# Will this change to a Trainium2 kernel pass its check?

The kernel runs 3 model parts in a row (ast, owsm, falcon3) on the 8 cores of one Trainium2 chip. It is written with Tile and Bass and kept as a source tree under src/, which a build step joins into one file. The check builds it, runs it in the instruction-level simulator with the race detector on, and compares the outputs with a reference. The source before the change passes.

## The change

~~~diff
--- a/src/ast/config.py
+++ b/src/ast/config.py
@@ -1,6 +1,7 @@
 LAYERS, D, KT, FF = 2, 768, 6, 3072
 Q, HALF = 320, 40
 Q_TILES = ((0, 107), (107, 107), (214, 106))
+LOADS = [("a0up4", "a1qkv"), ("a1up5", "in3")]
 EXCHANGES = ["gather_a0", "scatter_a0", "gather_a1", "scatter_a1", "y0"]
 TURN_BANKS, OUT_BANKS, BACK_BANKS, UP_BANKS, BIAS_BANK, WARM_BANK = (4, 5), (0, 1), (4, 5), (2, 3, 6, 7), 7, 6
 WARM_NORM, WARM_GATHER, WARM_SCATTER, WARM_FEED = 12, (8, 12), 8, 7
--- a/src/ast/layer.py
+++ b/src/ast/layer.py
@@ -1,10 +1,13 @@
 from src.ast import attend, feed, norm, output, project
+from src.ast.config import LOADS
 def run(s, l, x, after, others):
     got = norm.attention(s, l, x, after)
+    s.stream.allow(LOADS[l][0], got)
     others[0]()
     folded, biases = project.prepare(s, l)
     ready = project.keys_and_queries(s, l, got, folded, biases)
     arrived = attend.run(s, l, ready, project.relay(s, got))
+    s.stream.allow(LOADS[l][1], arrived)
     others[1]()
     out = output.run(s, l, arrived)
     return feed.run(s, l, out, others[2])
--- a/src/common/attention.py
+++ b/src/common/attention.py
@@ -78,13 +78,13 @@
         return done
     def run(self, hooks):
         n = len(self.tiles)
-        for t in range(n + 2):
+        for t in range(n + 3):
             if t < n:
                 self.scores(t)
             if t in hooks:
                 hooks[t]()
-            if 0 <= t - 1 < n:
-                self.turn(t - 1)
             if 0 <= t - 2 < n:
-                self.mix(t - 2)
+                self.turn(t - 2)
+            if 0 <= t - 3 < n:
+                self.mix(t - 3)
 
--- a/src/common/hidden.py
+++ b/src/common/hidden.py
@@ -1,5 +1,6 @@
 from src.common.arena import T
 def open_bank(s, bank, bias, lo, tiles, pick, n=T):
+    s.pe.wait(s.rows.ready())
     s.free.take(s.pe, of=[bank])
     for j in range(tiles):
         s.nc.tensor.matmul(s.a.bank(bank, tiles * n)[:, n * j:n * j + n], s.rows.row(bias, lo + 128 * j, 128), pick(lo + 128 * j), start=j == 0, stop=False, skip_group_check=True)
--- a/src/common/setup.py
+++ b/src/common/setup.py
@@ -9,7 +9,7 @@
     nc, a, ins = s.nc, s.a, s.ins
     x = Loads(s.tc, "x")
     x.start(nc.sync.dma_start(out=a["y_bf"][0:T, 0:768], in_=ins["ast_x"][:, :]))
-    s.stream.run(1)
+    s.stream.allow("a0qkv")
     s.table("natural_log_exp")
     for c, eps in ((norm.EPS, 1e-5), (norm.EPS6, 1e-6)):
         s.act.wait(s.dve.step(nc.vector.memset(a["stats"][:, c:c + 1], eps)))
@@ -18,7 +18,6 @@
     s.cols = [Columns(s, s.act, 0, ast_plan.columns(ins), ast_plan.BIAS16)]
     s.qrows = Rows(s, "qrows", s.sp, ast_plan.projection_rows(ins) + owsm_plan.projection_rows(ins), consts.fill(s, s.dve, "qrows"))
     s.rows = Rows(s, "rows", s.sp, ast_plan.rows(ins) + owsm_plan.rows(ins), consts.fill(s, s.pool, "rows"))
-    s.stream.run()
     return [x.all()]
 def rest(s):
     nc, a, ins = s.nc, s.a, s.ins
--- a/src/common/stream.py
+++ b/src/common/stream.py
@@ -1,7 +1,6 @@
 from src.common import arena
 from src.common.order import Loads
-LANES = 4
-SHORT = 256
+LANES = 3
 class Piece:
     def __init__(self, name, shape, parts):
         self.name, self.shape, self.parts = name, shape, parts
@@ -11,7 +10,7 @@
         self.nc, self.sp, self.pe, self.touch, self.pieces = tc.nc, sp, pe, touch, pieces
         self.lanes = [Loads(tc, f"lane{i}") for i in range(LANES)]
         self.index = {p.name: i for i, p in enumerate(pieces)}
-        self.next, self.used, self.tile, self.landed = 0, [], {}, {}
+        self.next, self.limit, self.gates, self.used, self.tile, self.landed = 0, 0, {}, [], {}, {}
         at, live = arena.RING, []
         for i, p in enumerate(pieces):
             if at + p.bytes > arena.END:
@@ -19,16 +18,17 @@
             p.at, at = at, at + p.bytes
             p.need = max((j + 1 for j, q in live if q.at < p.at + p.bytes and p.at < q.at + q.bytes), default=0)
             live = [(j, q) for j, q in live if j >= p.need] + [(i, p)]
-    def run(self, n=None):
-        end = len(self.pieces) if n is None else self.next + n
-        while self.next < end and self.pieces[self.next].need <= len(self.used):
+    def allow(self, last, *marks):
+        self.gates[self.limit] = marks
+        self.limit = self.index[last] + 1
+        self.run()
+    def run(self):
+        while self.next < self.limit and self.pieces[self.next].need <= len(self.used):
             p, lane = self.pieces[self.next], self.lanes[self.next % LANES]
-            self.sp.wait(lane.all(), *self.used[p.need - 1:p.need] if p.need else ())
+            self.sp.wait(lane.all(), *self.gates.pop(self.next, ()), *self.used[p.need - 1:p.need] if p.need else ())
             t = self.tile[p.name] = self.touch(self.nc.alloc_sbuf_tensor_at("w_" + p.name, p.shape, arena.BF, offset=p.at))
             for where, src in p.parts:
-                for at in range(0, src.shape[-1], SHORT):
-                    c = slice(at, min(at + SHORT, src.shape[-1]))
-                    lane.start(self.nc.sync.dma_start(out=t[where][..., c], in_=src[..., c]))
+                lane.start(self.nc.sync.dma_start(out=t[where], in_=src))
             self.landed[p.name] = lane.all()
             self.next += 1
     def get(self, name, *lines):
--- a/src/common/tokens.py
+++ b/src/common/tokens.py
@@ -4,6 +4,7 @@
 class Product:
     def __init__(self, s, banks, back, tiles, bias):
         self.s, self.nc, self.banks, self.back, self.half = s, s.nc, banks, back, tiles // 2
+        s.pe.wait(s.rows.ready())
         s.free.take(s.pe, of=banks)
         for m in range(tiles):
             self.matmul(m, s.rows.row(bias, 128 * m, 128), s.rows.pick(bias, T), start=m % self.half == 0)
--- a/src/common/warm.py
+++ b/src/common/warm.py
@@ -1,8 +1,8 @@
 def keep(s, bank, n):
     s.free.take(s.pe, of=[bank])
-    s.pe.wait(s.rows.ready())
-    rows = s.a["rows"]
+    s.pe.wait(s.qrows.ready())
+    rows = s.a["qrows"]
     for _ in range(n):
-        mm = s.nc.tensor.matmul(s.a.bank(bank, 512), rows[:, 0:128], rows[:, 512:1024], start=True, stop=True)
+        mm = s.nc.tensor.matmul(s.a.bank(bank, 512), rows[:, 0:128], rows[:, 0:512], start=True, stop=True)
     s.pe.step(mm)
 
--- a/src/owsm/config.py
+++ b/src/owsm/config.py
@@ -1,6 +1,7 @@
 D, KT, XT = 1024, 8, 6
 TAPS, MERGE_TAPS = 5, 3
 WIN, EDGE = 82, 3
+LOADS = ("oqkv", "merge1", "up1")
 EXCHANGES = ["gather_o", "edges", "scatter_o"]
 TURN_BANKS, UNIT_BANKS, GATE_BANKS, UNIT_TURN_BANKS, BIAS_BANK = (4, 5), (2, 3), (0, 1), (6, 7), 7
 CONV_BANKS, LOC_BANKS, ATT_BANKS, MERGE_BANKS = (0, 1), (2, 3), (4, 5), ((6, 7), (0, 1))
--- a/src/owsm/layer.py
+++ b/src/owsm/layer.py
@@ -1,6 +1,9 @@
 from src.owsm import attend, edges, local, merge, mlp, norm, output, project, unit
+from src.owsm.config import LOADS
 def attention(s, after, clean, y0):
+    s.stream.allow(LOADS[0], *after)
     got, hloc = norm.run(s, after)
+    s.stream.allow(LOADS[1], got)
     x_ready = norm.residual(s, after)
     folded, biases = project.prepare(s)
     cleared = project.clear(s)
@@ -14,6 +17,7 @@
     s.dve.wait(clean, s.toeplitz)
     extended = []
     arrived = attend.run(s, ready, relayed, {6: lambda: extended.append(edges.extend(s, edges_got))})
+    s.stream.allow(LOADS[2], arrived)
     y0.arrive()
     return arrived, extended[0], x_ready
 def branches(s, arrived, extended, x_ready, taps):
--- a/src/schedule.py
+++ b/src/schedule.py
@@ -72,6 +72,7 @@
             mark = owsm_layer.branches(s, *marks, made)
         with section(s, "hidden", [y1.done()]):
             got = falcon_norm.send(s, mark)
+            s.stream.allow("fdown3", got)
             y1.send([got])
             res = down.residual(s, y1.rows, y1.got)
             hid = hidden.run(s, falcon_norm.gain(s, got))
~~~

## Review

The diff changes weight streaming (gates through allow, three lanes), attention turn offsets, row waits, and the warm source tile. This look asks how the old stream places pieces, waits for lanes and touches tiles.

~~~text
$ cat -n src/common/stream.py | sed -n '1,40p'
1	from src.common import arena
2	from src.common.order import Loads
3	LANES = 4
4	SHORT = 256
5	class Piece:
6	    def __init__(self, name, shape, parts):
7	        self.name, self.shape, self.parts = name, shape, parts
8	        self.bytes = arena.size(shape, arena.BF)
9	class Stream:
10	    def __init__(self, tc, sp, pe, touch, pieces):
11	        self.nc, self.sp, self.pe, self.touch, self.pieces = tc.nc, sp, pe, touch, pieces
12	        self.lanes = [Loads(tc, f"lane{i}") for i in range(LANES)]
13	        self.index = {p.name: i for i, p in enumerate(pieces)}
14	        self.next, self.used, self.tile, self.landed = 0, [], {}, {}
15	        at, live = arena.RING, []
16	        for i, p in enumerate(pieces):
17	            if at + p.bytes > arena.END:
18	                at = arena.RING
19	            p.at, at = at, at + p.bytes
20	            p.need = max((j + 1 for j, q in live if q.at < p.at + p.bytes and p.at < q.at + q.bytes), default=0)
21	            live = [(j, q) for j, q in live if j >= p.need] + [(i, p)]
22	    def run(self, n=None):
23	        end = len(self.pieces) if n is None else self.next + n
24	        while self.next < end and self.pieces[self.next].need <= len(self.used):
25	            p, lane = self.pieces[self.next], self.lanes[self.next % LANES]
26	            self.sp.wait(lane.all(), *self.used[p.need - 1:p.need] if p.need else ())
27	            t = self.tile[p.name] = self.touch(self.nc.alloc_sbuf_tensor_at("w_" + p.name, p.shape, arena.BF, offset=p.at))
28	            for where, src in p.parts:
29	                for at in range(0, src.shape[-1], SHORT):
30	                    c = slice(at, min(at + SHORT, src.shape[-1]))
31	                    lane.start(self.nc.sync.dma_start(out=t[where][..., c], in_=src[..., c]))
32	            self.landed[p.name] = lane.all()
33	            self.next += 1
34	    def get(self, name, *lines):
35	        for line in lines or (self.pe,):
36	            line.wait(self.landed[name])
37	        return self.touch(self.tile[name])
38	    def done(self, name, mark):
39	        self.used += [mark] * (self.index[name] + 1 - len(self.used))
40	        self.run()
~~~

The change edits src/schedule.py near its line 75. This look asks in which order sections run and which engine objects the stream uses.

~~~text
$ cat -n src/schedule.py | sed -n '1,80p'
1	from src.ast import config as ast_config
2	from src.ast import layer as ast_layer
3	from src.ast import plan as ast_plan
4	from src.common import setup
5	from src.common.arena import BF, T
6	from src.common.exchange import CORES, Exchange
7	from src.common.section import section
8	from src.common.state import State
9	from src.common.stream import Stream
10	from src.falcon3 import config as falcon_config
11	from src.falcon3 import down, hidden
12	from src.falcon3 import norm as falcon_norm
13	from src.falcon3 import plan as falcon_plan
14	from src.owsm import config as owsm_config
15	from src.owsm import edges
16	from src.owsm import layer as owsm_layer
17	from src.owsm import plan as owsm_plan
18	from src.owsm import positions
19	from src.owsm import taps
20	class Result:
21	    def __init__(self, s, name, width):
22	        self.s, self.name, self.width = s, name, width
23	        self.rows, self.home = s.nc.dram_tensor(name, [640, width], BF), s.tc.alloc_semaphore(name + "_home")
24	    def send(self, after):
25	        self.got, gone = self.s.exchange.gather(self.name, self.rows[:, :], self.s.a["y_bf"][0:T, 0:self.width], "R t d -> S (R t) d", after)
26	        self.s.free.give("y_bf", gone)
27	    def arrive(self):
28	        self.s.pool.wait(self.got)
29	        self.s.nc.gpsimd.drain().then_inc(self.home, 1)
30	    def done(self):
31	        return self.home, 1, [self.rows[:, :]]
32	    def store(self, out):
33	        for i in range(2):
34	            c = slice(self.width // 2 * i, self.width // 2 * (i + 1))
35	            self.s.nc.sync.dma_start(out=out[:, c], in_=self.rows[:, c])
36	def ast(s):
37	    marks, x = setup.begin(s), s.a["y_bf"][0:T, 0:768]
38	    clean, made, hankel = [], [], []
39	    def columns():
40	        for i, c in enumerate(s.cols[1:]):
41	            c.turn(s.ident, ast_config.TURN_BANKS[i])
42	        clean.append(edges.clear(s))
43	    def diagonals(l):
44	        if l == 0:
45	            hankel.append(positions.load(s))
46	        made.append(taps.build(s, l, ast_config.LAYERS))
47	    def bias():
48	        s.toeplitz = positions.flip(s, hankel[0])
49	    def nothing():
50	        pass
51	    for l in range(ast_config.LAYERS):
52	        others = [bias if l else lambda: setup.rest(s), nothing if l else columns, lambda: diagonals(l)]
53	        marks = ast_layer.run(s, l, x, marks, others)
54	        x = s.a["x"][0:T, 0:768]
55	    return marks, made[-1], clean[0]
56	def run(tc, ins, outs):
57	    s = State(tc, ins, outs)
58	    nc, a = s.nc, s.a
59	    y0, y1 = Result(s, "y0", 768), Result(s, "y1", 1024)
60	    names = ast_config.EXCHANGES + owsm_config.EXCHANGES + falcon_config.EXCHANGES
61	    shared = [a[n][:] for n in ("hall", "recv", "edges", "fall", "fgot", "fout")] + [y0.rows[:, :], y1.rows[:, :]]
62	    with nc.allow_low_precision("bf16 matmul operands"), tc.collective(replica_groups=CORES, shared_outs=shared, sems=2 * len(names)) as handle:
63	        s.exchange = Exchange(s, handle, names)
64	        pieces = ast_plan.pieces(ins) + owsm_plan.pieces(ins) + falcon_plan.pieces(ins)
65	        s.stream = Stream(tc, s.sp, s.pe, a.touch, pieces)
66	        with section(s, "ast"):
67	            mark, made, clean = ast(s)
68	        with section(s, "owsm", [y0.done()]):
69	            marks = owsm_layer.attention(s, mark, clean, y0)
70	        y0.store(outs[0])
71	        with section(s, "branches"):
72	            mark = owsm_layer.branches(s, *marks, made)
73	        with section(s, "hidden", [y1.done()]):
74	            got = falcon_norm.send(s, mark)
75	            y1.send([got])
76	            res = down.residual(s, y1.rows, y1.got)
77	            hid = hidden.run(s, falcon_norm.gain(s, got))
78	            y1.arrive()
79	        y1.store(outs[1])
80	        with section(s, "down"):
~~~

The stream takes its lanes from src/common/order.py. This look asks how Loads, marks and step objects count completions, since the new gates hand marks from other engines to the sp queue.

~~~text
$ cat -n src/common/order.py | sed -n '1,38p'
1	class Line:
2	    def __init__(self, tc, eng, name):
3	        self.eng, self.sem, self.n, self.seen = eng, tc.alloc_semaphore(name), 0, {}
4	    def step(self, inst):
5	        inst.then_inc(self.sem, 1)
6	        self.n += 1
7	        return self, self.n
8	    def last(self):
9	        return self, self.n
10	    def wait(self, *marks):
11	        for by, n in marks:
12	            if n > self.seen.get(by, 0):
13	                self.eng.wait_ge(by.sem, n)
14	                self.seen[by] = n
15	class Loads:
16	    def __init__(self, tc, name):
17	        self.sem, self.n = tc.alloc_semaphore(name), 0
18	    def start(self, dma):
19	        dma.then_inc(self.sem, 16)
20	        self.n += 16
21	    def all(self):
22	        return self, self.n
23	class Arrival:
24	    def __init__(self, handle):
25	        self.handle, self.sem, self.n = handle, handle.sem, 0
26	    def add(self, n):
27	        self.n += n
28	        return self, self.n
29	class Credits:
30	    def __init__(self):
31	        self.users = {}
32	    def take(self, *lines, of):
33	        for name in of:
34	            marks = self.users.pop(name, ())
35	            for line in lines:
36	                line.wait(*marks)
37	    def give(self, name, *marks):
38	        self.users[name] = [*self.users.get(name, ()), *marks]
~~~

The change shifts the run loop of src/common/attention.py by one tile. This look asks which banks and buffers scores, turn and mix use and how they are guarded.

~~~text
$ cat -n src/common/attention.py | sed -n '1,80p'
1	from concourse import mybir
2	ALU, ACT, AX = mybir.AluOpType, mybir.ActivationFunctionType, mybir.AxisListType
3	SCORES, TURN, MIX = ((0, 1), (2, 3)), (4, 5), (6, 7)
4	class Tile:
5	    def __init__(self, q, k, v, nq, group, mix, root, ready, bias=None):
6	        self.q, self.k, self.v, self.nq, self.group, self.mix, self.root, self.ready, self.bias = q, k, v, nq, group, mix, root, ready, bias
7	class Pipeline:
8	    def __init__(self, s, tiles, part, finish):
9	        self.s, self.nc, self.tiles, self.part, self.finish = s, s.nc, tiles, part, finish
10	        self.top, self.exp, self.root, self.turned, self.copied, self.mixed = ([None] * len(tiles) for _ in range(6))
11	    def small(self, t, kind):
12	        n = self.tiles[t].nq
13	        return self.s.a["small"][0:n, 3 * t + kind:3 * t + kind + 1]
14	    def prob(self, t):
15	        return self.s.a["prob"][0:self.tiles[t].nq, t % 3]
16	    def scores(self, t):
17	        s, nc, x = self.s, self.nc, self.tiles[t]
18	        s.pe.wait(*x.ready)
19	        s.free.take(s.pe, of=SCORES[t % 2])
20	        out = s.a.bank(SCORES[t % 2][0], 320, 2)[0:x.nq]
21	        for i in range(2):
22	            mm = nc.tensor.matmul(out[:, i, :], x.q, x.k[:, 320 * i:320 * i + 320], start=True, stop=True)
23	        s.dve.wait(s.pe.step(mm), *([self.exp[t - 2]] if x.bias is not None and t >= 2 else []))
24	        if x.bias is None:
25	            src, sign = out, 1.0
26	            self.top[t] = s.dve.step(nc.vector.tensor_reduce(self.small(t, 0), out, AX.XY, ALU.max, negate=True))
27	        else:
28	            src, sign = s.a["biased"][0:x.nq, t % 2, :].rearrange("q (i r) -> q i r", i=2), -1.0
29	            bias = x.bias.rearrange("q (i r) -> q i r", i=2)
30	            self.top[t] = s.dve.step(nc.vector.tensor_tensor_reduce(src, out, bias, -1.0, 3.0e38, ALU.add, ALU.min, self.small(t, 0)))
31	        s.act.wait(self.top[t], *([self.turned[t - 3]] if t >= 3 else []))
32	        self.exp[t] = s.act.step(nc.scalar.activation(self.prob(t).rearrange("q (i r) -> q i r", i=2), src, ACT.Exp, bias=self.small(t, 0), scale=sign, accum_out=self.small(t, 1)))
33	        for b in SCORES[t % 2]:
34	            s.free.give(b, self.exp[t] if x.bias is None else self.top[t])
35	    def turn(self, t):
36	        s, nc, n, b = self.s, self.nc, self.tiles[t].nq, TURN[t % 2]
37	        s.pe.wait(self.exp[t])
38	        s.free.take(s.pe, of=[b])
39	        out = s.a.bank_bf(b, 640).rearrange("p (j q) -> p j q", j=5)[:, :, 0:n]
40	        for j in range(5):
41	            mm = nc.tensor.transpose(out[:, j, :], self.prob(t)[:, 128 * j:128 * j + 128], s.a["ident"][0:n, 0:n])
42	        self.turned[t] = s.pe.step(mm)
43	        s.dve.wait(self.exp[t])
44	        self.root[t] = s.dve.step(nc.vector.reciprocal(s.a["roots"][0:n, t:t + 1], self.small(t, 1)))
45	        line = s.dve if t % 3 == 2 else s.act
46	        line.wait(self.turned[t], *([self.mixed[t - 2]] if t >= 2 else []))
47	        copy = nc.scalar.copy if line is s.act else nc.vector.tensor_copy
48	        self.copied[t] = line.step(copy(s.a["probt"][:, t % 2, :, 0:n], out))
49	        s.free.give(b, self.copied[t])
50	    def mix(self, t):
51	        s, nc, x = self.s, self.nc, self.tiles[t]
52	        banks = sorted({x.mix[0], x.root[0]})
53	        if t == 0 or self.tiles[t - 1].group != x.group:
54	            s.free.take(s.pe, of=banks)
55	        s.pe.wait(self.root[t])
56	        b, at = x.root
57	        mm = nc.tensor.matmul(s.a.bank(b, 512)[:, at:at + x.nq], s.a["roots"][0:x.nq, t:t + 1].broadcast_to([x.nq, 128]), s.a["ident"][0:x.nq, 0:x.nq], start=True, stop=True)
58	        rooted = s.pe.step(mm)
59	        s.pe.wait(self.copied[t])
60	        b, at = x.mix
61	        for j in range(5):
62	            mm = nc.tensor.matmul(s.a.bank(b, 512)[:, at:at + x.nq], x.v(j), s.a["probt"][:, t % 2, j, 0:x.nq], start=j == 0, stop=j == 4)
63	        self.mixed[t] = s.pe.step(mm)
64	        if t + 1 == len(self.tiles) or self.tiles[t + 1].group != x.group:
65	            done = self.close(x, self.mixed[t], rooted if len(banks) == 2 else self.mixed[t])
66	            for b in banks:
67	                s.free.give(b, done)
68	    def close(self, x, mixed, rooted):
69	        s, g = self.s, x.group
70	        rows, n = self.part(g)
71	        b, at = x.root
72	        root = s.a["rootb"][rows, g % 2, 0:n]
73	        s.act.wait(rooted)
74	        s.free.take(s.act, of=[("rootb", g % 2)])
75	        s.dve.wait(s.act.step(self.nc.scalar.copy(root, s.a.bank(b, 512)[rows, at + x.nq - n:at + x.nq])), mixed)
76	        done = self.finish(g, s.a.bank(x.mix[0], n)[rows], root)
77	        s.free.give(("rootb", g % 2), done)
78	        return done
79	    def run(self, hooks):
80	        n = len(self.tiles)
~~~

Stream.get raises when a piece was never issued, so gates may leave landed unset; attention waits name turned[t-3] and mixed[t-2], likely built in time. Order.py shows waits skipped once seen reaches the count, and warm.keep loses its rows wait. This look asks for every line in src/ that names rows or qrows as the state's row tables, so unwaited readers show.

~~~text
$ grep -rnE 'rows\.(row|pick|ready)|\.qrows|s\.rows|"q?rows"|warm\.keep|keep\(' src
src/common/tokens.py:9:            self.matmul(m, s.rows.row(bias, 128 * m, 128), s.rows.pick(bias, T), start=m % self.half == 0)
src/common/warm.py:1:def keep(s, bank, n):
src/common/warm.py:3:    s.pe.wait(s.rows.ready())
src/common/warm.py:4:    rows = s.a["rows"]
src/common/arena.py:17:    ("ident", [P, P], BF), ("flip", [P, P], BF), ("cols", [P, 384], F32), ("cols16", [P, 32], BF), ("rows", [P, 1024], BF), ("qrows", [P, 640], BF),
src/common/setup.py:19:    s.qrows = Rows(s, "qrows", s.sp, ast_plan.projection_rows(ins) + owsm_plan.projection_rows(ins), consts.fill(s, s.dve, "qrows"))
src/common/setup.py:20:    s.rows = Rows(s, "rows", s.sp, ast_plan.rows(ins) + owsm_plan.rows(ins), consts.fill(s, s.pool, "rows"))
src/common/fold.py:9:        nc.tensor.matmul(ps[:, i:i + 1], s.qrows.row(name, lo, 128), s.qrows.pick(name, 1), start=True, stop=False)
src/common/fold.py:21:    nc.tensor.matmul(ps, s.qrows.pick(name, 128), s.qrows.row(name, 0, n), start=True, stop=False)
src/common/hidden.py:5:        s.nc.tensor.matmul(s.a.bank(bank, tiles * n)[:, n * j:n * j + n], s.rows.row(bias, lo + 128 * j, 128), pick(lo + 128 * j), start=j == 0, stop=False, skip_group_check=True)
src/owsm/norm.py:9:    warm.keep(s, WARM_BANK, WARM_NORM)
src/owsm/edges.py:31:        mark = g.step(nc.gpsimd.tensor_scalar(a["pick"][:, i, 0:WIN], a["valid"][:, 0:WIN], s.rows.pick(name, 1), None, ALU.mult))
src/owsm/mlp.py:29:        hidden.open_bank(s, b, "b_mup", 512 * i, 4, lambda lo: s.rows.pick("b_mup", T, lo))
src/owsm/mlp.py:30:    warm.keep(s, WARM_BANK, WARM_MLP)
src/owsm/unit.py:13:        nc.tensor.matmul(a.bank(b, 512)[0:T], s.rows.pick("b_in", T, 1024), s.rows.row("b_in", 1024 + 512 * i, 512), start=True, stop=False)
src/owsm/unit.py:23:        hidden.open_bank(s, b, "b_in", 512 * i, 4, lambda lo: s.rows.pick("b_in", T, lo))
src/owsm/ffn.py:17:        pairs = [(s.rows.pick(b, T), s.rows.row(b, 512 * i, 512))]
src/owsm/ffn.py:32:            pairs = [(s.rows.row("b_mup", 512 * i + 128 * m, 128), s.rows.pick("b_mup", T))]
src/ast/norm.py:9:        warm.keep(s, WARM_BANK, WARM_NORM)
src/ast/output.py:9:    warm.keep(s, WARM_BANK, WARM_SCATTER)
src/ast/feed.py:12:        hidden.open_bank(s, b, f"a{l}b_up", 128 * TILES * i, TILES, lambda lo: s.rows.pick(f"a{l}b_up", T, lo))
src/ast/feed.py:13:    warm.keep(s, TURN_BANKS[0], WARM_FEED)
src/ast/project.py:14:    _, biases = fold.bias_columns(s, BIAS_BANK, 0, columns, [s.qrows.ready(), s.cols[0].ready])
src/ast/project.py:23:    warm.keep(s, WARM_BANK, WARM_GATHER[l])
src/ast/ffn.py:14:            pairs = [(s.rows.row(f"a{l}b_up", 128 * m, 128), s.rows.pick(f"a{l}b_up", T))]
src/ast/ffn.py:18:        pairs = [(s.rows.pick(f"a{l}b_down", T), s.rows.row(f"a{l}b_down", 384 * i, 384))]
~~~

The stream places pieces from arena.RING to arena.END. This look asks where these bounds lie, who else lies in that memory, and what touch does for a tensor.

~~~text
$ cat -n src/common/arena.py | sed -n '1,56p'
1	from concourse import mybir
2	BF, F32 = mybir.dt.bfloat16, mybir.dt.float32
3	BASE, END = 16512, 229344
4	P, T, C = 128, 80, 8
5	def size(shape, dtype):
6	    n = 1
7	    for d in shape[1:]:
8	        n *= d
9	    return -(-n * (2 if dtype == BF else 4) // 32) * 32
10	def plan(entries, at):
11	    out = {}
12	    for name, shape, dtype in entries:
13	        out[name] = (at, shape, dtype)
14	        at += size(shape, dtype)
15	    return out, at
16	FIXED, AT = plan([
17	    ("ident", [P, P], BF), ("flip", [P, P], BF), ("cols", [P, 384], F32), ("cols16", [P, 32], BF), ("rows", [P, 1024], BF), ("qrows", [P, 640], BF),
18	    ("stats", [P, 64], F32), ("small", [P, 64], F32), ("roots", [P, 16], BF), ("rootb", [P, 2, 320], BF), ("biases", [P, 16], F32), ("x", [P, 1024], F32), ("y_bf", [P, 1024], BF),
19	    ("xhat", [P, 1024], BF), ("xmine", [P, 8 * T], BF), ("hmine", [P, 8, T], BF), ("yt", [P, 8, T], BF), ("hall", [P, C, 6 * T], BF), ("send", [P, 672], BF),
20	    ("recv", [P, C * 84], BF), ("vrow", [P, 192], BF), ("hidt", [P, 24, T], BF), ("spare", [P, 640], BF),
21	], BASE)
22	ATTEND, ATTEND_END = plan([
23	    ("hallk", [P, 6, C * T], BF), ("qt", [P, 2, 640], BF), ("kt", [P, 2, 640], BF), ("v", [P, 5, 192], BF), ("prob", [P, 3, 640], BF), ("probt", [P, 2, 5, P], BF),
24	], AT)
25	OWSM, OWSM_END = plan([
26	    ("hloc", [P, 8, T], BF), ("aext", [P, 8, 82], BF), ("uext", [P, 8, 86], BF), ("edge", [P, 2, 40], BF), ("edges", [P, 10, 2, 40], BF),
27	    ("valid", [P, 96], BF), ("pick", [P, 2, 96], BF), ("gated", [P, 8, 82], BF), ("pair", [P, 16, 82], BF), ("merged", [P, 16, T], BF),
28	    ("taps", [P, 40, P], BF), ("mtaps", [P, 48, P], BF),
29	], ATTEND_END)
30	OVER = [
31	    plan([("raw", [P, 2, P], F32)], FIXED["hidt"][0]), plan([("u32", [P, 1024], F32)], FIXED["hidt"][0]), plan([("biased", [P, 2, 640], F32)], FIXED["hidt"][0]),
32	    plan([("mixn", [P, 672], BF)], FIXED["send"][0]), plan([("toeplitz", [P, 2, 1152], BF)], OWSM["pair"][0]), plan([("hankel", [P, 2, 1152], BF)], OWSM["mtaps"][0] + 7680),
33	    plan([("stage", [P, 3, P], BF)], OWSM["gated"][0]),
34	    plan([("fall", [P, C, 8 * T], BF), ("fh", [P, 16, 96], BF), ("fsilu", [P, 2, 384], F32), ("fhid", [P, 8, 96], BF)], ATTEND["hallk"][0]),
35	    plan([("fpart", [P, 2048], BF), ("fgot", [P, C, 256], BF), ("fres", [P, 256], BF), ("ffin", [P, 256], BF), ("fout", [P, C, 256], BF)], OWSM["taps"][0]),
36	]
37	RING = OWSM_END
38	PLAN = FIXED | ATTEND | OWSM
39	for over, _ in OVER:
40	    PLAN = PLAN | over
41	assert FIXED["hidt"][0] + size([P, 1280], F32) <= AT and OVER[-2][1] <= ATTEND_END and OVER[-1][1] <= OWSM_END
42	class Arena:
43	    def __init__(self, tc):
44	        self.nc = tc.nc
45	        self.slab = self.nc.alloc_sbuf_tensor("arena", [P, (END - self.nc.sbuf_base) // 2 - 64], BF)
46	        self.psum = self.nc.alloc_psum_tensor("banks", [P, 8, 512], F32)
47	        self.t = {name: self.nc.alloc_sbuf_tensor_at(name, shape, dtype, offset=at) for name, (at, shape, dtype) in PLAN.items()}
48	        self.touched = {}
49	    def __getitem__(self, name):
50	        return self.touch(self.t[name])
51	    def touch(self, tensor):
52	        return self.touched.setdefault(tensor.name, tensor)
53	    def bank(self, b, width, n=1):
54	        return self.psum[:, b:b + n, 0:width] if n > 1 else self.psum[:, b, 0:width]
55	    def bank_bf(self, b, width):
56	        return self.psum[:, b, 0:width // 2].bitcast(BF)
~~~

The stream limits depend on the piece order and names. This look asks for the pieces of the ast plan, with shapes, so that indices and ring offsets can be summed.

~~~text
$ grep -rnE . src/ast/plan.py
1:from src.ast.config import D, FF, KT, LAYERS
2:from src.common.stream import Piece
3:ALL = slice(None)
4:def pieces(ins):
5:    out = []
6:    for l in range(LAYERS):
7:        parts = [((ALL, ALL, slice(192 * i, 192 * i + 192)), ins["ast_w_" + n][l].rearrange("(k p) n -> p k n", p=128)) for i, n in enumerate("qkv")]
8:        out.append(Piece(f"a{l}qkv", [128, KT, 576], parts))
9:        wo = ins["ast_w_o"][l].rearrange("(g r) n -> r g n", g=4)
10:        out.append(Piece(f"a{l}oA", [128, 4, D], [(ALL, wo[0:128])]))
11:        out.append(Piece(f"a{l}oB", [128, 4, D], [(slice(64, 128), wo[128:192])]))
12:        up = ins["ast_w_up"][l].rearrange("(k p) n -> p k n", p=128)
13:        out += [Piece(f"a{l}up{i}", [128, KT, 512], [(ALL, up[:, :, 512 * i:512 * i + 512])]) for i in range(6)]
14:        down = ins["ast_w_down"][l].rearrange("(i k p) n -> p i k n", p=128, k=4)
15:        out += [Piece(f"a{l}down{i}", [128, 4, D], [(ALL, down[:, i])]) for i in range(6)]
16:    return out
17:def names(n):
18:    return [f"a{l}b_{n}" for l in range(LAYERS)]
19:def rows(ins):
20:    up = ins["ast_b_up"][:, :].rearrange("l (r f) -> (l r) f", f=1024)
21:    return [(0, names("up"), FF // 1024, up, 0), (6, names("o"), 1, ins["ast_b_o"][:, :], 0), (8, names("down"), 1, ins["ast_b_down"][:, :], 0)]
22:def projection_rows(ins):
23:    return [(0, names(n), 1, ins["ast_b_" + n][:, :], 192 * i) for i, n in enumerate("qkv")]
24:def columns(ins):
25:    return [([f"a{l}{n}" for l in range(LAYERS)], ins["ast_" + n][:, :].rearrange("l (k f) -> (l k) f", f=128)) for n in ("g_a", "b_a", "g_m", "b_m")]
26:BIAS16 = ("a0b_a", LAYERS * KT)
~~~

The three plan files are joined in schedule.py line 64. This look asks for the owsm pieces, their order against in3, oqkv, merge1 and up1, and the row tables.

~~~text
$ cat -n src/owsm/plan.py | sed -n '1,30p'
1	from src.common.stream import Piece
2	from src.owsm.config import MERGE_TAPS, TAPS
3	ALL = slice(None)
4	def by_columns(ins, name, key, order):
5	    src = ins["owsm_w_" + key][:, :].rearrange("(k p) n -> p k n", p=128)
6	    return [Piece(f"{name}{i}", [128, 8, 512], [(ALL, src[:, :, 512 * i:512 * i + 512])]) for i in order]
7	def by_rows(ins, name, key, order):
8	    src = ins["owsm_w_" + key][:, :].rearrange("(i k p) n -> p i k n", p=128, k=4)
9	    return [Piece(f"{name}{i}", [128, 4, 1024], [(ALL, src[:, i])]) for i in order]
10	def pieces(ins):
11	    qkv = [((ALL, i), ins["owsm_w_" + n][:, :].rearrange("(k p) n -> p k n", p=128)) for i, n in enumerate("qkv")]
12	    return (by_columns(ins, "in", "in", (2, 3, 0, 1)) + [Piece("oqkv", [128, 3, 8, 128], qkv)] + by_columns(ins, "out", "out", range(2))
13	            + by_columns(ins, "oo", "o", range(2)) + by_rows(ins, "merge", "merge", (2, 3, 0, 1)) + by_columns(ins, "mup", "mup", range(4))
14	            + by_rows(ins, "mdown", "mdown", range(4)))
15	def rows(ins):
16	    out, r = [], 10
17	    for n in ("in", "mup", "o", "out", "merge", "mdown"):
18	        src = ins["owsm_b_" + n][:].rearrange("(r f) -> r f", f=1024)
19	        out.append((r, ["b_" + n], src.shape[0], src, 0))
20	        r += src.shape[0]
21	    return out
22	def projection_rows(ins):
23	    return [(2, ["b_" + n], 1, ins["owsm_b_" + n][:].rearrange("(r f) -> r f", r=1), 128 * i) for i, n in enumerate("qkv")]
24	def columns(ins):
25	    return [([n], ins["owsm_" + n][:].rearrange("(k f) -> k f", f=128)) for n in ("g_a", "b_a", "g_g", "b_g", "g_s", "b_s", "g_m", "b_m")]
26	BIAS16 = ("b_a", 8)
27	def taps(ins):
28	    return [([f"tap{j}" for j in range(TAPS)], ins["owsm_taps"][:, :].rearrange("j (k f) -> (j k) f", f=128))]
29	def merge_taps(ins):
30	    return [([f"mtap{j}" for j in range(MERGE_TAPS)], ins["owsm_merge_taps"][:, :].rearrange("j (k f) -> (j k) f", f=128))]
~~~

The limits up1 and fdown3 likely belong to the falcon3 plan. This look asks for its pieces, order and shapes.

~~~text
$ cat -n src/falcon3/plan.py | sed -n '1,12p'
1	from src.common.stream import Piece
2	ALL = slice(None)
3	def pieces(ins):
4	    out = []
5	    for i in range(4):
6	        for n in ("gate", "up"):
7	            src = ins["falcon3_w_" + n][:, :].rearrange("(k p) n -> p k n", p=128)
8	            out.append(Piece(f"{n}{i}", [128, 16, 256], [(ALL, src[:, :, 256 * i:256 * i + 256])]))
9	    src = ins["falcon3_w_down"][:, :].rearrange("(i k p) n -> p i k n", p=128, k=2)
10	    return out + [Piece(f"fdown{i}", [128, 2, 2048], [(ALL, src[:, i])]) for i in range(4)]
11	def columns(ins):
12	    return [(["fg"], ins["falcon3_g_m"][:].rearrange("(k f) -> k f", f=128))]
~~~

Stream.get and done decide which pieces must be issued by when. This look asks for each get, done and run of the stream in the ast folder, to place the first layer against its gates.

~~~text
$ grep -rnE 'stream\.(get|done|run)' src/ast
src/ast/output.py:7:    wa, wb = s.stream.get(f"a{l}oA"), s.stream.get(f"a{l}oB")
src/ast/output.py:14:    s.stream.done(f"a{l}oB", product.mark)
src/ast/feed.py:21:            return s.stream.get(f"a{l}up{m // 4}")[:, k, 128 * (m % 4):128 * (m % 4) + 128]
src/ast/feed.py:23:        s.stream.done(f"a{l}up{(TILES * i + TILES) // 4 - 1}", mark)
src/ast/feed.py:31:        w, rhs = s.stream.get(f"a{l}down{k // 4}"), a["hidt"][:, k, :]
src/ast/feed.py:37:                s.stream.done(f"a{l}down{k // 4}", s.pe.step(mm))
src/ast/feed.py:41:    s.stream.done(f"a{l}down5", product.mark)
src/ast/project.py:11:    w = s.stream.get(f"a{l}qkv", s.pe, s.dve)
src/ast/project.py:21:    nc, a, pe, w = s.nc, s.a, s.pe, s.stream.get(f"a{l}qkv")
src/ast/project.py:59:    nc, a, pe, w = s.nc, s.a, s.pe, s.stream.get(f"a{l}qkv")
src/ast/project.py:73:    s.stream.done(f"a{l}qkv", pe.last())
~~~

RING 108192 to END 229344 gives 121152 bytes; a1up1 wraps, and limits are 1, 8, 16, 24, 32, 35, 43, 55, 63. Since oqkv follows in0 to in3 in the plan, this look asks where units run relative to it.

~~~text
$ cat -n src/owsm/layer.py | sed -n '1,22p'
1	from src.owsm import attend, edges, local, merge, mlp, norm, output, project, unit
2	def attention(s, after, clean, y0):
3	    got, hloc = norm.run(s, after)
4	    x_ready = norm.residual(s, after)
5	    folded, biases = project.prepare(s)
6	    cleared = project.clear(s)
7	    unit_marks, gate = unit.project(s, hloc)
8	    centred = unit.centre(s, unit_marks)
9	    ready = project.keys_and_queries(s, got, folded, biases, cleared)
10	    relayed = project.relay(s, got)
11	    own = unit.turn(s, centred)
12	    edges_got = edges.gather(s, [*own, gate], clean)
13	    y0.send(after)
14	    s.dve.wait(clean, s.toeplitz)
15	    extended = []
16	    arrived = attend.run(s, ready, relayed, {6: lambda: extended.append(edges.extend(s, edges_got))})
17	    y0.arrive()
18	    return arrived, extended[0], x_ready
19	def branches(s, arrived, extended, x_ready, taps):
20	    loc = local.run(s, extended, taps)
21	    att = output.run(s, arrived)
22	    return mlp.run(s, merge.run(s, att, loc, x_ready))
~~~

Unit's gets are in code not yet read. This look asks the order of those gets and the banks that unit uses.

~~~text
$ cat -n src/owsm/unit.py | sed -n '1,47p'
1	from concourse import mybir
2	from src.common import hidden, norm
3	from src.common.arena import T
4	from src.owsm.config import EDGE, GATE_BANKS, KT, UNIT_BANKS, UNIT_TURN_BANKS
5	ALU, ACT = mybir.AluOpType, mybir.ActivationFunctionType
6	def project(s, hloc):
7	    nc, a = s.nc, s.a
8	    s.pe.wait(*hloc)
9	    unit, gate = [], []
10	    for i, b in enumerate(UNIT_BANKS):
11	        w = s.stream.get(f"in{2 + i}")
12	        s.free.take(s.pe, of=[b])
13	        nc.tensor.matmul(a.bank(b, 512)[0:T], s.rows.pick("b_in", T, 1024), s.rows.row("b_in", 1024 + 512 * i, 512), start=True, stop=False)
14	        for k in range(KT):
15	            mm = nc.tensor.matmul(a.bank(b, 512)[0:T], a["hloc"][:, k, :], w[:, k, :], start=False, stop=k == KT - 1)
16	        mark = s.pe.step(mm)
17	        s.stream.done(f"in{2 + i}", mark)
18	        s.act.wait(mark)
19	        unit.append(s.act.step(nc.scalar.activation(a["u32"][0:T, 512 * i:512 * i + 512], a.bank(b, 512)[0:T], ACT.Gelu_apprx_tanh)))
20	        s.free.give(b, unit[-1])
21	    for i, b in enumerate(GATE_BANKS):
22	        w = s.stream.get(f"in{i}")
23	        hidden.open_bank(s, b, "b_in", 512 * i, 4, lambda lo: s.rows.pick("b_in", T, lo))
24	        mark = s.pe.step(hidden.add_tiles(s, b, 4, lambda k, m: w[:, k, 128 * m:128 * m + 128], [a["hloc"][:, k, :] for k in range(KT)]))
25	        s.stream.done(f"in{i}", mark)
26	        s.act.wait(mark)
27	        gate.append(s.act.step(nc.scalar.activation(a["aext"][:, 4 * i:4 * i + 4, 1:T + 1], a.bank(b, 320).rearrange("p (m t) -> p m t", m=4), ACT.Gelu_apprx_tanh)))
28	        s.free.give(b, gate[-1])
29	    s.table("natural_log_exp")
30	    return unit, gate[-1]
31	def centre(s, unit):
32	    u = s.a["u32"][0:T]
33	    root = norm.moments(s, [u[:, 0:512], u[:, 512:1024]], unit)
34	    return norm.centre(s, u, 1024, root)
35	def turn(s, marks):
36	    nc, a, done = s.nc, s.a, [None, None]
37	    for i, (ps, mark) in enumerate(norm.turn(s, UNIT_TURN_BANKS, KT, marks)):
38	        line = (s.dve, s.act)[i]
39	        line.wait(mark)
40	        for k in range(4):
41	            out, g, b = a["uext"][:, 4 * i + k, EDGE:EDGE + T], s.cols[1].col("g_s", 4 * i + k), s.cols[1].col("b_s", 4 * i + k)
42	            if i == 0:
43	                done[i] = s.dve.step(nc.vector.tensor_scalar(out, ps[:, k, :], g, b, ALU.mult, ALU.add))
44	            else:
45	                done[i] = s.act.step(nc.scalar.activation(out, ps[:, k, :], ACT.Identity, bias=b, scale=g))
46	        s.free.give(UNIT_TURN_BANKS[i], done[i])
47	    return done
~~~

Unit gets in2, in3, in0, in1. Open: the bodies of tokens.Product, fold and feed.py, and Tile's handling of sp between sections. Does the changed kernel pass the check?

## Verdict

1. The change gates weight loads on sp, uses three lanes and unsplit DMAs, delays turn and mix by one tile, and moves the row waits.
2. Missing pieces: the limits are indices 1, 8, 16, 24, 32, 35, 43, 55, 63. In the lines read, each get follows its allow. Needs are met: a1up5 needs 5 with 15 used, merge1 needs 29 with 30 used, fdown3 needs 49.
3. Ring overwrite: placement, used and the sp wait on used[need-1] stay; unit marks in2, in3, in0 and in1 done.
4. Lanes: sp waits lane.all() before each piece and readers wait the full total, so no other increment meets the count.
5. Deadlock: gates are earlier marks. Tile's own ordering was not opened; likely fine.
6. Rows: open_bank and Product wait first; unit.py line 13 follows on pe. Warm reads qrows after qrows.ready.
7. Pipeline: scores(t) waits turned[t-3], built one iteration earlier; prob has three slots; turn waits mixed[t-2], also earlier; bank credits keep order.
8. The gates on sp weigh most and come out ordered.

Forecast: passes.

## The check

~~~text
tile_stack_ast_owsm_falcon3.py: 44 modules, 1445 lines
Relative error of output 0 in the simulator: 4.431e-03
Relative error of output 1 in the simulator: 5.514e-03
Relative error of output 2 in the simulator: 6.321e-03
1 passed
~~~

## What the pass rests on

The check passed, with errors below 0.007 on the three outputs. The moved row wait seems to carry the change most. This look asks whether Product's wait stands ahead of its row reads and what else in the class waits on pe.

~~~text
$ cat -n src/common/tokens.py | sed -n '1,47p'
1	from concourse import mybir
2	from src.common.arena import T
3	ALU = mybir.AluOpType
4	class Product:
5	    def __init__(self, s, banks, back, tiles, bias):
6	        self.s, self.nc, self.banks, self.back, self.half = s, s.nc, banks, back, tiles // 2
7	        s.pe.wait(s.rows.ready())
8	        s.free.take(s.pe, of=banks)
9	        for m in range(tiles):
10	            self.matmul(m, s.rows.row(bias, 128 * m, 128), s.rows.pick(bias, T), start=m % self.half == 0)
11	    def matmul(self, m, lhsT, rhs, start=False, stop=False):
12	        b, j = divmod(m, self.half)
13	        out = self.s.a.bank(self.banks[b], self.half * T)[:, T * j:T * j + T]
14	        return self.nc.tensor.matmul(out, lhsT, rhs, start=start, stop=stop, skip_group_check=True)
15	    def add(self, weights, rhs):
16	        for m in range(2 * self.half):
17	            mm = self.matmul(m, weights(m), rhs)
18	        return mm
19	    def finish(self, terms, last=False):
20	        s, nc, a, w = self.s, self.nc, self.s.a, 128 * self.half
21	        out = a["y_bf"] if last else a["x"]
22	        if last:
23	            s.free.take(s.dve, of=["y_bf"])
24	        copied, done = [], []
25	        s.free.take(s.dve, s.act, of=["yt"])
26	        for b, line in enumerate((s.dve, s.act)):
27	            for m in range(self.half * b, self.half * (b + 1)):
28	                for i, (weights, rhs) in enumerate(terms):
29	                    mm = self.matmul(m, weights(m), rhs, stop=i == len(terms) - 1)
30	            self.mark = s.pe.step(mm)
31	            line.wait(self.mark)
32	            copy = nc.vector.tensor_copy if line is s.dve else nc.scalar.copy
33	            copied.append(line.step(copy(a["yt"][:, self.half * b:self.half * (b + 1), :].rearrange("p m t -> p (m t)"), a.bank(self.banks[b], self.half * T))))
34	            s.free.give(self.banks[b], copied[b])
35	        for b in range(2):
36	            s.pe.wait(copied[b])
37	            s.free.take(s.pe, of=[self.back[b]])
38	            ps = a.bank_bf(self.back[b], w)[0:T]
39	            for j in range(self.half):
40	                mm = nc.tensor.transpose(ps[:, 128 * j:128 * j + 128], a["yt"][:, self.half * b + j, :], a["ident"][:])
41	            turned = s.pe.step(mm)
42	            s.dve.wait(turned)
43	            c = slice(w * b, w * b + w)
44	            done.append(s.dve.step(nc.vector.tensor_tensor(out[0:T, c], a["x"][0:T, c], ps, ALU.add)))
45	            s.free.give(self.back[b], done[b])
46	        s.free.give("yt", turned)
47	        return done
~~~

The verdict left the first pe reader of rows unread. This look asks where ast output constructs Product, and whether warm or another wait comes before it on pe.

~~~text
$ cat -n src/ast/output.py | sed -n '1,15p'
1	from src.ast import attend
2	from src.ast.config import BACK_BANKS, KT, OUT_BANKS, WARM_BANK, WARM_SCATTER
3	from src.common import warm
4	from src.common.tokens import Product
5	def run(s, l, arrived):
6	    recv = attend.got(s.a)
7	    wa, wb = s.stream.get(f"a{l}oA"), s.stream.get(f"a{l}oB")
8	    product = Product(s, OUT_BANKS, BACK_BANKS, KT, f"a{l}b_o")
9	    warm.keep(s, WARM_BANK, WARM_SCATTER)
10	    s.pe.wait(arrived)
11	    for g in range(4):
12	        product.add(lambda m: wa[:, g, 128 * m:128 * m + 128], recv[:, 0, 80 * g:80 * g + 80])
13	    marks = product.finish([(lambda m, g=g: wb[64:128, g, 128 * m:128 * m + 128], recv[64:128, 1, 80 * g:80 * g + 80]) for g in range(4)])
14	    s.stream.done(f"a{l}oB", product.mark)
15	    return marks
~~~

Another wait on the rows load could hide a lost one. This look asks for every line in src/ that calls ready() or all(), so that the complete list of waits on the rows semaphore shows.

~~~text
$ grep -rnE '\.ready\(\)|\.all\(\)|Product\(|fill\(' src
src/common/tokens.py:7:        s.pe.wait(s.rows.ready())
src/common/warm.py:3:    s.pe.wait(s.qrows.ready())
src/common/stream.py:28:            self.sp.wait(lane.all(), *self.gates.pop(self.next, ()), *self.used[p.need - 1:p.need] if p.need else ())
src/common/stream.py:32:            self.landed[p.name] = lane.all()
src/common/setup.py:19:    s.qrows = Rows(s, "qrows", s.sp, ast_plan.projection_rows(ins) + owsm_plan.projection_rows(ins), consts.fill(s, s.dve, "qrows"))
src/common/setup.py:20:    s.rows = Rows(s, "rows", s.sp, ast_plan.rows(ins) + owsm_plan.rows(ins), consts.fill(s, s.pool, "rows"))
src/common/setup.py:21:    return [x.all()]
src/common/setup.py:26:    s.dve.wait(*[consts.fill(s, s.pool, n) for n in ("qt", "kt", "send", "vrow")][-1:])
src/common/consts.py:13:def fill(s, line, name, value=0.0):
src/common/vectors.py:14:        return self.loads.all()
src/common/vectors.py:38:        s.pe.wait(ident, self.loads.all())
src/common/hidden.py:3:    s.pe.wait(s.rows.ready())
src/owsm/merge.py:28:    product, terms = Product(s, SUM_BANKS, BACK_BANKS, KT, "b_" + weights), []
src/owsm/positions.py:14:    s.pe.wait(loads.all(), s.flip)
src/ast/output.py:8:    product = Product(s, OUT_BANKS, BACK_BANKS, KT, f"a{l}b_o")
src/ast/feed.py:29:    product, terms = Product(s, OUT_BANKS, BACK_BANKS, KT, f"a{l}b_down"), []
src/ast/project.py:14:    _, biases = fold.bias_columns(s, BIAS_BANK, 0, columns, [s.qrows.ready(), s.cols[0].ready])
src/falcon3/down.py:29:    return loads.all()
~~~

The listing shows two pe waits on rows.ready(), in tokens.py line 7 and hidden.py line 3, and Product in ast/output.py line 8 comes before any wait there on rows. Does taking tokens.py line 7 away leave the first read of rows unordered?

Line 7 of src/common/tokens.py guards the bias row matmuls of Product against the rows loads that setup.py line 20 starts on sp. Before the change warm.keep waited for them in project.py line 23; now it waits for qrows, so this wait comes first on pe. Without it pe reads rows in ast output of layer 0 with no wait on the rows semaphore. The kernel should fail with a data race between the rows loads and that matmul, unless the detector credits queue order on sp.

~~~diff
--- a/src/common/tokens.py
+++ b/src/common/tokens.py
@@ -4,7 +4,6 @@
 class Product:
     def __init__(self, s, banks, back, tiles, bias):
         self.s, self.nc, self.banks, self.back, self.half = s, s.nc, banks, back, tiles // 2
-        s.pe.wait(s.rows.ready())
         s.free.take(s.pe, of=banks)
         for m in range(tiles):
             self.matmul(m, s.rows.row(bias, 128 * m, 128), s.rows.pick(bias, T), start=m % self.half == 0)
~~~

The race detector likely reports a RaceCondition on the rows tile, between a load on sp and the first bias matmul at tokens.py in the ast section; the build itself should go through.

~~~text
tile_stack_ast_owsm_falcon3.py: 44 modules, 1444 lines
Relative error of output 0 in the simulator: 4.431e-03
Relative error of output 1 in the simulator: 5.514e-03
Relative error of output 2 in the simulator: 6.321e-03
1 passed
~~~

The kernel passed without the Product wait, so that wait is not what carries safety; the queue order of sp or another order likely covers the rows loads. This look asks how src/owsm/local.py reads out0 and marks it done, since mdown2 reuses its bytes at need 36.

~~~text
$ cat -n src/owsm/local.py | sed -n '1,29p'
1	from concourse import mybir
2	from src.common import hidden
3	from src.owsm.config import CONV_BANKS, KT, LOC_BANKS, TAPS, WIN
4	ALU = mybir.AluOpType
5	def run(s, extended, taps):
6	    nc, a = s.nc, s.a
7	    s.pe.wait(extended, taps)
8	    s.dve.wait(extended)
9	    gated = []
10	    for i, b in enumerate(CONV_BANKS):
11	        s.free.take(s.pe, of=[b])
12	        for k in range(4):
13	            for j in range(TAPS):
14	                mm = nc.tensor.matmul(a.bank(b, 4 * WIN)[:, WIN * k:WIN * k + WIN], a["taps"][:, TAPS * (4 * i + k) + j, :], a["uext"][:, 4 * i + k, j:j + WIN], start=j == 0, stop=j == TAPS - 1)
15	        s.dve.wait(s.pe.step(mm))
16	        src = a.bank(b, 4 * WIN).rearrange("p (k t) -> p k t", k=4)
17	        gated.append(s.dve.step(nc.vector.tensor_tensor(a["gated"][:, 4 * i:4 * i + 4, :], src, a["aext"][:, 4 * i:4 * i + 4, :], ALU.mult)))
18	        s.free.give(b, gated[-1])
19	    out = []
20	    for i, b in enumerate(LOC_BANKS):
21	        w = s.stream.get(f"out{i}")
22	        hidden.open_bank(s, b, "b_out", 512 * i, 4, lambda lo: a["pick"][:, 0, 0:WIN], WIN)
23	        s.pe.wait(*gated)
24	        mark = s.pe.step(hidden.add_tiles(s, b, 4, lambda k, m: w[:, k, 128 * m:128 * m + 128], [a["gated"][:, k, :] for k in range(KT)], n=WIN))
25	        s.stream.done(f"out{i}", mark)
26	        s.act.wait(mark)
27	        out.append(s.act.step(nc.scalar.copy(a["pair"][:, 8 + 4 * i:12 + 4 * i, :].rearrange("p k t -> p (k t)"), a.bank(b, 4 * WIN))))
28	        s.free.give(b, out[-1])
29	    return out
~~~

Local.py reads out0 in lines 21 to 24 and marks it done with that pe step; mdown2 at ring offset 106496 takes the bytes of out0, and no gate lies between pieces 43 and 54. Does the ring fail without the used marks in stream.py line 28?

In line 28 of src/common/stream.py the used mark holds each load until pe has read the piece whose ring bytes it takes. The new gates cover this for pieces up to 42, but mdown2 (index 49, need 36) follows the gate at index 43 and lands at ring offset 106496, where out0 lies. Without the mark line 28 names the lane alone for mdown2, so the load of mdown2 and the pe matmuls on out0 in local.py line 24 are unordered. The kernel should fail with a data race or a read of bytes that another tensor wrote.

~~~diff
--- a/src/common/stream.py
+++ b/src/common/stream.py
@@ -25,7 +25,7 @@
     def run(self):
         while self.next < self.limit and self.pieces[self.next].need <= len(self.used):
             p, lane = self.pieces[self.next], self.lanes[self.next % LANES]
-            self.sp.wait(lane.all(), *self.gates.pop(self.next, ()), *self.used[p.need - 1:p.need] if p.need else ())
+            self.sp.wait(lane.all(), *self.gates.pop(self.next, ()))
             t = self.tile[p.name] = self.touch(self.nc.alloc_sbuf_tensor_at("w_" + p.name, p.shape, arena.BF, offset=p.at))
             for where, src in p.parts:
                 lane.start(self.nc.sync.dma_start(out=t[where], in_=src))
~~~

The build should go through and the run should fail in the branches section at a reused ring piece, likely w_out0 against w_mdown2, as a RaceCondition or as a read potentially conflicting with the newer tensor.

~~~text
tile_stack_ast_owsm_falcon3.py: 44 modules, 1445 lines
E   concourse.bass_interp.WorkerRaceCondition: Worker process crashed during simulation: 1 (exit code 1), 2 (exit code 1), 3 (exit code 1), 4 (exit code 1), 5 (exit code 1), 6 (exit code 1), 7 (exit code 1), 8 (exit code 1)
E   Worker 1 raised bass_rust.RaceCondition: Single-core race (core 0)
E   WRITE(timed_kernel/w_mdown2_3062) without proper synchronization with prior op READ(timed_kernel/w_out0_2342) which is PE instruction #1708, but this WRITE is only synchronized with PE instructions through #1641. The current op is SDMA packets on HWDGE queue of SP (qSPDynamicHW) engines 0,1,2,3,4,5,6,7,8,9,10,11,12,13,14,15 (#72 on engine 0).
E   Prior Instruction I-3051 :  PE Matmult out=[dt.float32@banks_set+1188:[[4096, 128], [1, 82]]] in=[dt.bfloat16@timed_kernel/gated_130_set+410:[[656, 128], [1, 82]], dt.bfloat16@timed_kernel/w_out0_2342_set+2816:[[4096, 128], [1, 128]]] start_tensor_calc=False stop_tensor_calc=False tile_size=(128, 128) tile_position=(0, 0)  layer=timed_kernel
E   Current Instruction I-3063 :  SP DMACopy wait:S[end_owsm]>=4 out=[dt.bfloat16@timed_kernel/w_mdown2_3062_set:[[4096, 128], [1024, 4], [1, 1024]]] in=[dt.bfloat16@owsm_w_mdown_set+1048576:[[1024, 128], [131072, 4], [1, 1024]]] queue=qSPDynamicHW mode=Copy oob_is_err=True cce_op=AluOpType.bypass single_packet=False ant_dge_precooked=True  update:S[lane1]+=16 layer=timed_kernel
E   Prior READ AP: PhysicalAccessPattern(ap=[[4096, 128], [1, 128]], offset=2816, dtype=dt.bfloat16, dynamic_ap_info=None, memref='timed_kernel/w_out0_2342', memsetref='timed_kernel/w_out0_2342_set', shape_register=None, bass_ap=None)
E   Current WRITE AP: PhysicalAccessPattern(ap=[[4096, 128], [1024, 4], [1, 1024]], offset=0, dtype=dt.bfloat16, dynamic_ap_info=None, memref='timed_kernel/w_mdown2_3062', memsetref='timed_kernel/w_mdown2_3062_set', shape_register=None, bass_ap=None)
E   Shadow view of prior READ:1143
E   Shadow view of current WRITE:1850
E   Prior Instruction Traceback:
E     File "test_sim_stack_ast_owsm_falcon3.py", line 1161, in test_tile_stack_ast_owsm_falcon3
E       _rtest()
E     File "test_sim_stack_ast_owsm_falcon3.py", line 867, in test_tile_stack_ast_owsm_falcon3
E       _ret = tile_stack_ast_owsm_falcon3_kernel(tc, ins, outs)
E     File "src/main.py:9, in tile_stack_ast_owsm_falcon3_kernel
E       schedule__run(tc, ins, outs)
E     File "src/schedule.py:72, in schedule__run
E       mark = owsm_layer__branches(s, *marks, made)
E     File "src/owsm/layer.py:24, in owsm_layer__branches
E       loc = owsm_local__run(s, extended, taps)
E     File "src/owsm/local.py:24, in owsm_local__run
E       mark = s.pe.step(common_hidden__add_tiles(s, b, 4, lambda k, m: w[:, k, 128 * m:128 * m + 128], [a["gated"][:, k, :] for k in range(owsm_config__KT)], n=owsm_config__WIN))
E     File "src/common/hidden.py:13, in common_hidden__add_tiles
E       mm = s.nc.tensor.matmul(out[:, n * j:n * j + n], weights(k, j), r, start=False, stop=k == len(rhs) - 1, skip_group_check=True)
E   Current Instruction Traceback:
E     File "test_sim_stack_ast_owsm_falcon3.py", line 1161, in test_tile_stack_ast_owsm_falcon3
E       _rtest()
E     File "test_sim_stack_ast_owsm_falcon3.py", line 867, in test_tile_stack_ast_owsm_falcon3
E       _ret = tile_stack_ast_owsm_falcon3_kernel(tc, ins, outs)
E     File "src/main.py:9, in tile_stack_ast_owsm_falcon3_kernel
E       schedule__run(tc, ins, outs)
E     File "src/schedule.py:72, in schedule__run
E       mark = owsm_layer__branches(s, *marks, made)
E     File "src/owsm/layer.py:24, in owsm_layer__branches
E       loc = owsm_local__run(s, extended, taps)
E     File "src/owsm/local.py:25, in owsm_local__run
E       s.stream.done(f"out{i}", mark)
E     File "src/common/stream.py:40, in done
E       self.run()
E     File "src/common/stream.py:31, in run
E       lane.start(self.nc.sync.dma_start(out=t[where], in_=src))
E   caused by RuntimeError: in instruction I-3063: OpDebugInfo(OpDebugInfoData { op_name: None, tensorizer_id: None, filename: Some("tile_stack_ast_owsm_falcon3.py"), lineno: Some(180), bass_funcname: Some("common_stream__Stream.run"), kernel_name: Some("test_tile_stack_ast_owsm_falcon3:timed_kernel"), 
E   (The other workers' errors are in this exception's `raised`, and on stderr.)
1 failed
~~~

## Why

The changed Stream.run in src/common/stream.py still puts the used mark into the sp wait, beside the lane total and any gate. For mdown2, with need 36, that mark is pe's step on out0 in src/owsm/local.py line 24. The second try dropped it, and a RaceCondition named the write of w_mdown2 against pe's read of w_out0: the read was PE instruction #1708, the write synchronized with PE only through #1641. The runs do not isolate the gates, the three lanes or the later turn and mix.

The first try slipped in taking src/common/tokens.py line 7 as the only order for pe's rows reads in ast output: the check passed without it, and no run isolates what orders them.

With used marks in the sp wait, the reuse of out0's bytes held; without them, it raced.

Read before the verdict: src/common/stream.py:1-40, src/schedule.py:1-80, src/common/order.py:1-38, src/common/attention.py:1-80, src/common/arena.py:1-56, src/owsm/plan.py:1-30, src/falcon3/plan.py:1-12, src/owsm/layer.py:1-22, src/owsm/unit.py:1-47.
